# Will this change to a Trainium2 kernel pass its check?

The kernel runs 3 model parts in a row (ast, owsm, falcon3) on the 8 cores of one Trainium2 chip. It is written with Tile and Bass and kept as a source tree under src/, which a build step joins into one file. The check builds it, runs it in the instruction-level simulator with the race detector on, and compares the outputs with a reference. The source before the change passes.

## The change

~~~diff
--- a/src/ast/config.py
+++ b/src/ast/config.py
@@ -1,8 +1,8 @@
 LAYERS, D, KT, FF = 2, 768, 6, 3072
 Q, HALF = 320, 40
 Q_TILES = ((0, 107), (107, 107), (214, 106))
-LOADS = [("a0up5", "a1up1"), ("oqkv", "oo1")]
+LOADS = [("a0up5", "a1up0"), ("a1down3", "out0")]
 EXCHANGES = ["gather_a0", "scatter_a0", "gather_a1", "scatter_a1", "y0"]
 TURN_BANKS, OUT_BANKS, BACK_BANKS, UP_BANKS, BIAS_BANK, WARM_BANK = (4, 5), (0, 1), (4, 5), (2, 3, 6, 7), 7, 6
-WARM_NORM, WARM_GATHER, WARM_SCATTER, WARM_FEED = 10, (7, 17), 6, 5
+WARM_NORM, WARM_GATHER, WARM_SCATTER, WARM_FEED = 10, (7, 13), 6, 5
 
--- a/src/owsm/config.py
+++ b/src/owsm/config.py
@@ -1,7 +1,7 @@
 D, KT, XT = 1024, 8, 6
 TAPS, MERGE_TAPS = 5, 3
 WIN, EDGE = 82, 3
-LOADS = ("mdown0", "up1")
+LOADS = ("mup1", "up2")
 EXCHANGES = ["gather_o", "edges", "scatter_o"]
 TURN_BANKS, UNIT_BANKS, GATE_BANKS, UNIT_TURN_BANKS, BIAS_BANK = (4, 5), (2, 3), (0, 1), (6, 7), 7
 CONV_BANKS, LOC_BANKS, ATT_BANKS, MERGE_BANKS = (0, 1), (2, 3), (4, 5), ((6, 7), (0, 1))
--- a/src/schedule.py
+++ b/src/schedule.py
@@ -30,9 +30,7 @@
     def done(self):
         return self.home, 1, [self.rows[:, :]]
     def store(self, out):
-        for i in range(2):
-            c = slice(self.width // 2 * i, self.width // 2 * (i + 1))
-            self.s.nc.sync.dma_start(out=out[:, c], in_=self.rows[:, c])
+        self.s.nc.sync.dma_start(out=out[:, :], in_=self.rows[:, :], max_dma_last_dim=2048)
 def ast(s):
     marks, x = setup.begin(s), s.a["y_bf"][0:T, 0:768]
     clean, made, hankel = [], [], []
~~~

## Review

The diff changes LOADS in both config files, WARM_GATHER in src/ast/config.py, and the store function in src/schedule.py. Which lines of src/ read LOADS, WARM_GATHER, or call store, and in which files do they lie?

~~~text
$ grep -rnE 'LOADS|WARM_GATHER|\.store\(|def store|max_dma_last_dim' src
src/schedule.py:32:    def store(self, out):
src/schedule.py:71:        y0.store(outs[0])
src/schedule.py:81:        y1.store(outs[1])
src/common/stream.py:34:                lane.start(self.nc.sync.dma_start(out=t[where], in_=src, max_dma_last_dim=SHORT))
src/owsm/config.py:4:LOADS = ("mdown0", "up1")
src/owsm/layer.py:2:from src.owsm.config import LOADS
src/owsm/layer.py:5:    s.stream.allow(LOADS[0], s.exchange.left("gather_o"))
src/owsm/layer.py:19:    s.stream.allow(LOADS[1], s.exchange.left("scatter_o"))
src/ast/config.py:4:LOADS = [("a0up5", "a1up1"), ("oqkv", "oo1")]
src/ast/config.py:7:WARM_NORM, WARM_GATHER, WARM_SCATTER, WARM_FEED = 10, (7, 17), 6, 5
src/ast/layer.py:2:from src.ast.config import LOADS
src/ast/layer.py:5:    s.stream.allow(LOADS[l][0], s.exchange.left(f"gather_a{l}"))
src/ast/layer.py:10:    s.stream.allow(LOADS[l][1], s.exchange.left(f"scatter_a{l}"))
src/ast/project.py:3:from src.ast.config import BIAS_BANK, HALF, KT, Q, WARM_BANK, WARM_GATHER
src/ast/project.py:23:    warm.keep(s, WARM_BANK, WARM_GATHER[l])
~~~

The grep answered that LOADS is read in src/ast/layer.py and src/owsm/layer.py through s.stream.allow, WARM_GATHER at src/ast/project.py line 23, and store at src/schedule.py lines 71 and 81. A dma_start with max_dma_last_dim stands at src/common/stream.py line 34. How does allow treat a name, and what does it make the loads wait for?

~~~text
$ cat -n src/common/stream.py | sed -n '1,60p'
1	from src.common import arena
2	from src.common.order import Loads
3	LANES, SHORT = 3, 2048
4	class Piece:
5	    def __init__(self, name, shape, parts, late=False):
6	        self.name, self.shape, self.parts, self.late = name, shape, parts, late
7	        self.bytes = arena.size(shape, arena.BF)
8	def by_rows(name, src):
9	    k = src.shape[0] // 128
10	    return Piece(name, [128, k, src.shape[1]], [((slice(None), j), src[128 * j:128 * j + 128, :]) for j in range(k)])
11	class Stream:
12	    def __init__(self, tc, sp, pe, touch, pieces):
13	        self.nc, self.sp, self.pe, self.touch, self.pieces = tc.nc, sp, pe, touch, pieces
14	        self.lanes = [Loads(tc, f"lane{i}") for i in range(LANES)]
15	        self.index = {p.name: i for i, p in enumerate(pieces)}
16	        self.next, self.limit, self.gates, self.marks, self.used, self.tile, self.landed = 0, 0, {}, {}, [], {}, {}
17	        at, live = arena.RING, []
18	        for i, p in enumerate(pieces):
19	            if at + p.bytes > arena.END:
20	                at = arena.RING
21	            p.at, at = at, at + p.bytes
22	            p.need = max((j + 1 for j, q in live if q.at < p.at + p.bytes and p.at < q.at + q.bytes), default=0)
23	            live = [(j, q) for j, q in live if j >= p.need] + [(i, p)]
24	    def allow(self, last, *marks):
25	        self.gates[self.limit] = marks
26	        self.limit = self.index[last] + 1
27	        self.run()
28	    def run(self):
29	        while self.next < self.limit and self.pieces[self.next].need <= len(self.used):
30	            p, lane = self.pieces[self.next], self.lanes[self.next % LANES]
31	            self.sp.wait(lane.all(), *self.gates.pop(self.next, ()), *self.used[p.need - 1:p.need] if p.need else ())
32	            t = self.tile[p.name] = self.touch(self.nc.alloc_sbuf_tensor_at("w_" + p.name, p.shape, arena.BF, offset=p.at))
33	            for where, src in p.parts:
34	                lane.start(self.nc.sync.dma_start(out=t[where], in_=src, max_dma_last_dim=SHORT))
35	            self.landed[p.name] = lane.all()
36	            self.next += 1
37	    def get(self, name, *lines):
38	        for line in lines or (self.pe,):
39	            line.wait(self.landed[name])
40	        return self.touch(self.tile[name])
41	    def done(self, name, mark):
42	        last = self.index[name]
43	        for i in range(len(self.used), last + 1):
44	            if i == last or not self.pieces[i].late:
45	                self.marks.setdefault(i, mark)
46	        while len(self.used) in self.marks:
47	            self.used.append(max([self.marks[len(self.used)], *self.used[-1:]], key=lambda m: m[1]))
48	        self.run()
~~~

Lines 24 to 36 of src/common/stream.py showed that allow raises the limit to a named piece and that run issues loads on nc.sync behind one sp.wait on the lane, the gate and the mark of the ring bytes' last user. The grep named src/schedule.py for store. In what order are the pieces listed, and what surrounds the stores and the layers there?

~~~text
$ cat -n src/schedule.py | sed -n '1,80p'
1	from src.ast import config as ast_config
2	from src.ast import layer as ast_layer
3	from src.ast import plan as ast_plan
4	from src.common import setup
5	from src.common.arena import BF, T
6	from src.common.exchange import CORES, Exchange
7	from src.common.section import section
8	from src.common.state import State
9	from src.common.stream import Stream
10	from src.falcon3 import config as falcon_config
11	from src.falcon3 import down, hidden
12	from src.falcon3 import norm as falcon_norm
13	from src.falcon3 import plan as falcon_plan
14	from src.owsm import config as owsm_config
15	from src.owsm import edges
16	from src.owsm import layer as owsm_layer
17	from src.owsm import plan as owsm_plan
18	from src.owsm import positions
19	from src.owsm import taps
20	class Result:
21	    def __init__(self, s, name, width):
22	        self.s, self.name, self.width = s, name, width
23	        self.rows, self.home = s.nc.dram_tensor(name, [640, width], BF), s.tc.alloc_semaphore(name + "_home")
24	    def send(self, after):
25	        self.got, gone = self.s.exchange.gather(self.name, self.rows[:, :], self.s.a["y_bf"][0:T, 0:self.width], "R t d -> S (R t) d", after)
26	        self.s.free.give("y_bf", gone)
27	    def arrive(self):
28	        self.s.pool.wait(self.got)
29	        self.s.nc.gpsimd.drain().then_inc(self.home, 1)
30	    def done(self):
31	        return self.home, 1, [self.rows[:, :]]
32	    def store(self, out):
33	        for i in range(2):
34	            c = slice(self.width // 2 * i, self.width // 2 * (i + 1))
35	            self.s.nc.sync.dma_start(out=out[:, c], in_=self.rows[:, c])
36	def ast(s):
37	    marks, x = setup.begin(s), s.a["y_bf"][0:T, 0:768]
38	    clean, made, hankel = [], [], []
39	    def columns():
40	        for i, c in enumerate(s.cols[1:]):
41	            c.turn(s.ident, ast_config.TURN_BANKS[i])
42	        clean.append(edges.clear(s))
43	    def first():
44	        setup.rest(s)
45	        hankel.append(positions.load(s))
46	    def diagonals(l):
47	        made.append(taps.build(s, l, ast_config.LAYERS))
48	    def bias():
49	        s.toeplitz = positions.flip(s, hankel[0])
50	    def nothing():
51	        pass
52	    for l in range(ast_config.LAYERS):
53	        others = [bias if l else first, nothing if l else columns, lambda: diagonals(l)]
54	        marks = ast_layer.run(s, l, x, marks, others)
55	        x = s.a["x"][0:T, 0:768]
56	    return marks, made[-1], clean[0]
57	def run(tc, ins, outs):
58	    s = State(tc, ins, outs)
59	    nc, a = s.nc, s.a
60	    y0, y1 = Result(s, "y0", 768), Result(s, "y1", 1024)
61	    names = ast_config.EXCHANGES + owsm_config.EXCHANGES + falcon_config.EXCHANGES
62	    shared = [a[n][:] for n in ("hall", "recv", "edges", "fall", "fgot", "fout")] + [y0.rows[:, :], y1.rows[:, :]]
63	    with nc.allow_low_precision("bf16 matmul operands"), tc.collective(replica_groups=CORES, shared_outs=shared, sems=2 * len(names)) as handle:
64	        s.exchange = Exchange(s, handle, names)
65	        pieces = ast_plan.pieces(ins) + owsm_plan.pieces(ins) + falcon_plan.pieces(ins)
66	        s.stream = Stream(tc, s.sp, s.pe, a.touch, pieces)
67	        with section(s, "ast"):
68	            mark, made, clean = ast(s)
69	        with section(s, "owsm", [y0.done()]):
70	            marks = owsm_layer.attention(s, mark, clean, y0)
71	        y0.store(outs[0])
72	        with section(s, "branches"):
73	            mark = owsm_layer.branches(s, *marks, made)
74	        with section(s, "hidden", [y1.done()]):
75	            got = falcon_norm.send(s, mark)
76	            s.stream.allow("fdown3", s.exchange.left("gather_f"))
77	            y1.send([got])
78	            res = down.residual(s, y1.rows, y1.got)
79	            hid = hidden.run(s, falcon_norm.gain(s, got))
80	            y1.arrive()
~~~

Lines 67 to 80 of src/schedule.py showed y0.store after the owsm section that lists y0.done(). Hazards: the reshaped DMA may be refused, the store may lose order against y0.rows, a later limit may issue loads before a gate, or an earlier limit may leave a tile unloaded. How does src/common/section.py use the done list?

~~~text
$ grep -rnE . src/common/section.py
1:from contextlib import contextmanager
2:@contextmanager
3:def section(s, name, others=()):
4:    end, done, s.a.touched = s.tc.alloc_semaphore("end_" + name), {}, {}
5:    with s.tc.tile_critical(name=name, done=done):
6:        yield
7:        lines = (s.pe, s.act, s.dve, s.pool)
8:        for line in lines:
9:            line.eng.drain().then_inc(end, 1)
10:        for sem, value, tensors in others:
11:            done[(sem, value)] = list(tensors)
12:        done[(end, len(lines))] = [t[:] for t in (*s.a.touched.values(), s.a.psum)]
~~~

Line 54 of src/schedule.py calls ast_layer.run, and the grep printed lines 5 and 10 of src/ast/layer.py as the places where LOADS is passed to allow. What calls stand between these limits and the exchanges of a layer?

~~~text
$ cat -n src/ast/layer.py | sed -n '1,60p'
1	from src.ast import attend, feed, norm, output, project
2	from src.ast.config import LOADS
3	def run(s, l, x, after, others):
4	    got = norm.attention(s, l, x, after)
5	    s.stream.allow(LOADS[l][0], s.exchange.left(f"gather_a{l}"))
6	    others[0]()
7	    folded, biases = project.prepare(s, l)
8	    ready = project.keys_and_queries(s, l, got, folded, biases)
9	    arrived = attend.run(s, l, ready, project.relay(s, got))
10	    s.stream.allow(LOADS[l][1], s.exchange.left(f"scatter_a{l}"))
11	    others[1]()
12	    out = output.run(s, l, arrived)
13	    return feed.run(s, l, out, others[2])
~~~

src/common/section.py lines 10 to 12 showed the tensors entered in the section's done dictionary under a semaphore and a count, and src/ast/layer.py lines 5 and 10 place allow after norm.attention and after attend.run. The grep printed lines 5 and 19 of src/owsm/layer.py for the other two limits. What stands between those limits there?

~~~text
$ cat -n src/owsm/layer.py | sed -n '1,60p'
1	from src.owsm import attend, edges, local, merge, mlp, norm, output, project, unit
2	from src.owsm.config import LOADS
3	def attention(s, after, clean, y0):
4	    got, hloc = norm.run(s, after)
5	    s.stream.allow(LOADS[0], s.exchange.left("gather_o"))
6	    x_ready = norm.residual(s, after)
7	    folded, biases = project.prepare(s)
8	    cleared = project.clear(s)
9	    unit_marks, gate = unit.project(s, hloc)
10	    centred = unit.centre(s, unit_marks)
11	    ready = project.keys_and_queries(s, got, folded, biases, cleared)
12	    relayed = project.relay(s, got)
13	    own = unit.turn(s, centred)
14	    edges_got = edges.gather(s, [*own, gate], clean)
15	    y0.send(after)
16	    s.dve.wait(clean, s.toeplitz)
17	    extended = []
18	    arrived = attend.run(s, ready, relayed, {6: lambda: extended.append(edges.extend(s, edges_got))})
19	    s.stream.allow(LOADS[1], s.exchange.left("scatter_o"))
20	    y0.arrive()
21	    return arrived, extended[0], x_ready
22	def branches(s, arrived, extended, x_ready, taps):
23	    loc = local.run(s, extended, taps)
24	    att = output.run(s, arrived)
25	    return mlp.run(s, merge.run(s, att, loc, x_ready))
~~~

The Piece lists built at line 65 of src/schedule.py decide what each LOADS name admits, and src/common/stream.py lines 37 to 48 decide who fetches and releases a piece. Which pieces are listed in which order, and which lines call get, done or left across src/?

~~~text
$ grep -rnE 'by_rows\(|Piece\(|stream\.(get|done|allow)|def left|RING|END\b|late=|for l in range|return .*pieces|stream\.' src
src/schedule.py:52:    for l in range(ast_config.LAYERS):
src/schedule.py:76:            s.stream.allow("fdown3", s.exchange.left("gather_f"))
src/common/arena.py:3:BASE, END = 16512, 229344
src/common/arena.py:22:ATTEND, ATTEND_END = plan([
src/common/arena.py:25:OWSM, OWSM_END = plan([
src/common/arena.py:29:], ATTEND_END)
src/common/arena.py:34:    plan([("fall", [P, C, 8 * T], BF), ("fh", [P, 16, 96], BF), ("fsilu", [P, 2, 384], F32), ("fhid", [P, 8, 96], BF)], ATTEND["hallk"][0]),
src/common/arena.py:37:RING = OWSM_END
src/common/arena.py:38:PLAN = FIXED | ATTEND | OWSM
src/common/arena.py:41:assert FIXED["hidt"][0] + size([P, 1280], F32) <= AT and OVER[-2][1] <= ATTEND_END and OVER[-1][1] <= OWSM_END
src/common/arena.py:45:        self.slab = self.nc.alloc_sbuf_tensor("arena", [P, (END - self.nc.sbuf_base) // 2 - 64], BF)
src/common/stream.py:5:    def __init__(self, name, shape, parts, late=False):
src/common/stream.py:8:def by_rows(name, src):
src/common/stream.py:10:    return Piece(name, [128, k, src.shape[1]], [((slice(None), j), src[128 * j:128 * j + 128, :]) for j in range(k)])
src/common/stream.py:17:        at, live = arena.RING, []
src/common/stream.py:19:            if at + p.bytes > arena.END:
src/common/stream.py:20:                at = arena.RING
src/common/setup.py:12:    s.stream.allow("a0qkv")
src/common/exchange.py:17:    def left(self, name):
src/owsm/output.py:10:    marks = hidden.add_banks(s, ATT_BANKS, 4, lambda k, m: s.stream.get(f"oo{k // 4}")[:, k % 4, 128 * m:128 * m + 128], [recv[:, k, :] for k in range(KT)], n=WIN)
src/owsm/output.py:11:    s.stream.done("oo1", marks[-1])
src/owsm/layer.py:5:    s.stream.allow(LOADS[0], s.exchange.left("gather_o"))
src/owsm/layer.py:19:    s.stream.allow(LOADS[1], s.exchange.left("scatter_o"))
src/owsm/mlp.py:32:    marks = hidden.add_banks(s, UP_BANKS, 4, lambda k, m: s.stream.get(f"mup{k // 2}")[:, k % 2, 128 * m:128 * m + 128], [a["hmine"][:, k, :] for k in range(KT)], ready)
src/owsm/mlp.py:33:    s.stream.done("mup3", marks[-1])
src/owsm/project.py:8:    nc, v, w = s.nc, s.dve, s.stream.get("oqkv", s.pe, s.dve)
src/owsm/project.py:26:    nc, a, pe, w = s.nc, s.a, s.pe, s.stream.get("oqkv")
src/owsm/project.py:59:        (b, j0, n), w = ((6, 0, 4), (7, 4, 1))[i], s.stream.get("oqkv")
src/owsm/project.py:72:            s.stream.done("oqkv", used)
src/owsm/unit.py:10:        return s.stream.get(f"in{k // 2}")[:, k % 2, at:at + n]
src/owsm/unit.py:23:    s.stream.done("in3", marks[-1])
src/owsm/merge.py:31:        w, rhs = s.stream.get(f"{weights}{k // 4}"), lhs[:, k, :]
src/owsm/merge.py:35:                s.stream.done(f"{weights}{k // 4}", s.pe.step(mm))
src/owsm/merge.py:39:    s.stream.done(f"{weights}{order[-1] // 4}", product.mark)
src/owsm/plan.py:6:    return [by_rows(f"{name}{i}", src[rows * i:rows * i + rows, :]) for i in order]
src/owsm/plan.py:9:    return ([Piece("oqkv", [128, 3, 8, 128], qkv, late=True)] + matrix(ins, "in", "in", 256, range(4)) + matrix(ins, "out", "out", 512, range(2))
src/owsm/local.py:22:    marks = hidden.add_banks(s, LOC_BANKS, 4, lambda k, m: s.stream.get(f"out{k // 4}")[:, k % 4, 128 * m:128 * m + 128], [a["gated"][:, k, :] for k in range(KT)], ready, WIN)
src/owsm/local.py:23:    s.stream.done("out1", marks[-1])
src/ast/output.py:7:    wa, wb = s.stream.get(f"a{l}oA"), s.stream.get(f"a{l}oB")
src/ast/output.py:14:    s.stream.done(f"a{l}oB", product.mark)
(63 lines in all)
~~~

The output showed get and done callers and the oqkv Piece marked late at src/owsm/plan.py line 9, but the list was cut at 40 lines, so the piece order stays open. The store hazard comes first: the diff gives a whole-tensor DMA with max_dma_last_dim=2048. What does the library do with that argument, and what does it refuse?

~~~text
$ grep -rnE 'max_dma_last_dim|max_last_dim|def (balance|split|optimize)_?\w*(dma|ap|last)\w*' lib/concourse
(library or docs, not printed)
~~~

The matches lay in compiled stubs, among them balance_dma_aps at lib/concourse/bass_core_rust.pyi line 744 with a default for the argument, and did not show what is refused. The piece order from src/owsm/plan.py lines 6 and 9 is still cut. Do the lists place a1up0, a1down3, out0, mup1 and up2 in rising order, and how does the WARM_GATHER caller's keep act?

~~~text
$ grep -rnE 'matrix\(|by_rows\(|Piece\(|def pieces|def keep|WARM_GATHER|left\(|f"a\{l\}|get\(f?"(up|f|hd|down)|range\([0-9]+\)\)' src
src/schedule.py:76:            s.stream.allow("fdown3", s.exchange.left("gather_f"))
src/common/warm.py:1:def keep(s, bank, n):
src/common/stream.py:8:def by_rows(name, src):
src/common/stream.py:10:    return Piece(name, [128, k, src.shape[1]], [((slice(None), j), src[128 * j:128 * j + 128, :]) for j in range(k)])
src/common/attention.py:11:        self.top, self.exp, self.root, self.turned, self.copied, self.mixed = ([None] * len(tiles) for _ in range(6))
src/common/exchange.py:2:CORES = [list(range(8))]
src/common/exchange.py:17:    def left(self, name):
src/owsm/layer.py:5:    s.stream.allow(LOADS[0], s.exchange.left("gather_o"))
src/owsm/layer.py:19:    s.stream.allow(LOADS[1], s.exchange.left("scatter_o"))
src/owsm/plan.py:4:def matrix(ins, name, key, rows, order):
src/owsm/plan.py:6:    return [by_rows(f"{name}{i}", src[rows * i:rows * i + rows, :]) for i in order]
src/owsm/plan.py:7:def pieces(ins):
src/owsm/plan.py:9:    return ([Piece("oqkv", [128, 3, 8, 128], qkv, late=True)] + matrix(ins, "in", "in", 256, range(4)) + matrix(ins, "out", "out", 512, range(2))
src/owsm/plan.py:10:            + matrix(ins, "oo", "o", 512, range(2)) + matrix(ins, "merge", "merge", 512, (2, 3, 0, 1)) + matrix(ins, "mup", "mup", 256, range(4))
src/owsm/plan.py:11:            + matrix(ins, "mdown", "mdown", 512, range(4)))
src/ast/norm.py:33:            g, b = (s.cols[0].col(f"a{l}{n}_m", 3 * i + k) for n in "gb")
src/ast/config.py:7:WARM_NORM, WARM_GATHER, WARM_SCATTER, WARM_FEED = 10, (7, 17), 6, 5
src/ast/output.py:7:    wa, wb = s.stream.get(f"a{l}oA"), s.stream.get(f"a{l}oB")
src/ast/output.py:8:    product = Product(s, OUT_BANKS, BACK_BANKS, KT, f"a{l}b_o")
src/ast/output.py:14:    s.stream.done(f"a{l}oB", product.mark)
src/ast/layer.py:5:    s.stream.allow(LOADS[l][0], s.exchange.left(f"gather_a{l}"))
src/ast/layer.py:10:    s.stream.allow(LOADS[l][1], s.exchange.left(f"scatter_a{l}"))
src/ast/feed.py:12:        hidden.open_bank(s, b, f"a{l}b_up", 128 * TILES * i, TILES, lambda lo: s.rows.pick(f"a{l}b_up", T, lo))
src/ast/feed.py:18:        return s.stream.get(f"a{l}up{k}")[:, 128 * m:128 * m + 128]
src/ast/feed.py:20:    s.stream.done(f"a{l}up5", marks[-1])
src/ast/feed.py:28:    product, terms = Product(s, OUT_BANKS, BACK_BANKS, KT, f"a{l}b_down"), []
src/ast/feed.py:30:        w, rhs = s.stream.get(f"a{l}down{k // 4}"), a["hidt"][:, k, :]
src/ast/feed.py:36:                s.stream.done(f"a{l}down{k // 4}", s.pe.step(mm))
src/ast/feed.py:40:    s.stream.done(f"a{l}down5", product.mark)
src/ast/project.py:3:from src.ast.config import BIAS_BANK, HALF, KT, Q, WARM_BANK, WARM_GATHER
src/ast/project.py:11:    w = s.stream.get(f"a{l}qkv", s.pe, s.dve)
src/ast/project.py:12:    norm_bias = [s.cols[0].col16(f"a{l}b_a", k) for k in range(KT)]
src/ast/project.py:13:    columns = [(f"a{l}b_{n}", lo, [w[:, k, PART[n] + lo:PART[n] + lo + 128] for k in range(KT)], norm_bias) for n, lo in COLUMNS.values()]
src/ast/project.py:15:    used, row = fold.value_row(s, BIAS_BANK, f"a{l}b_v", [w[:, k, 384:576] for k in range(KT)], norm_bias)
src/ast/project.py:17:    return fold.gains(s, w, w, [s.cols[0].col(f"a{l}g_a", k) for k in range(KT)], [used]), biases
src/ast/project.py:21:    nc, a, pe, w = s.nc, s.a, s.pe, s.stream.get(f"a{l}qkv")
src/ast/project.py:23:    warm.keep(s, WARM_BANK, WARM_GATHER[l])
src/ast/plan.py:4:def pieces(ins):
src/ast/plan.py:8:        out.append(Piece(f"a{l}qkv", [128, KT, 576], parts))
src/ast/plan.py:10:        out.append(Piece(f"a{l}oA", [128, 4, D], [((ALL, g), wo[0:128, g]) for g in range(4)]))
(52 lines in all)
~~~

src/owsm/plan.py lines 9 to 11 list oqkv, in, out, oo, merge, mup, mdown in that order, so out0 precedes mup1; the falcon3 order and keep's body were not shown. Does up2 precede fdown3, what do warm.keep's lines do with n, and which other lines put work or waits on nc.sync that moved loads or the store could block?

~~~text
$ grep -rnE 'range\(n\)|warm\.keep|WARM_BANK|bank\(bank|fdown|"up|up\{i|up\{k|nc\.sync|sp\.(wait|step)|self\.sp\b|s\.sp\b' src
src/schedule.py:35:            self.s.nc.sync.dma_start(out=out[:, c], in_=self.rows[:, c])
src/schedule.py:66:        s.stream = Stream(tc, s.sp, s.pe, a.touch, pieces)
src/schedule.py:76:            s.stream.allow("fdown3", s.exchange.left("gather_f"))
src/schedule.py:83:            s.sp.wait(down.finish(s, down.run(s, hid), res))
src/schedule.py:85:        nc.sync.dma_start(out=outs[2][:, :], in_=a["fout"][0:96].rearrange("t r c -> t (r c)"))
src/common/norm.py:35:        for k in range(n):
src/common/warm.py:5:    for _ in range(n):
src/common/warm.py:6:        mm = s.nc.tensor.matmul(s.a.bank(bank, 512), rows[:, 0:128], rows[:, 0:512], start=True, stop=True)
src/common/stream.py:13:        self.nc, self.sp, self.pe, self.touch, self.pieces = tc.nc, sp, pe, touch, pieces
src/common/stream.py:31:            self.sp.wait(lane.all(), *self.gates.pop(self.next, ()), *self.used[p.need - 1:p.need] if p.need else ())
src/common/stream.py:34:                lane.start(self.nc.sync.dma_start(out=t[where], in_=src, max_dma_last_dim=SHORT))
src/common/setup.py:11:    x.start(nc.sync.dma_start(out=a["y_bf"][0:T, 0:768], in_=ins["ast_x"][:, :]))
src/common/setup.py:19:    s.qrows = Rows(s, "qrows", s.sp, ast_plan.projection_rows(ins) + owsm_plan.projection_rows(ins), consts.fill(s, s.dve, "qrows"))
src/common/setup.py:20:    s.rows = Rows(s, "rows", s.sp, ast_plan.rows(ins) + owsm_plan.rows(ins), consts.fill(s, s.pool, "rows"))
src/common/setup.py:29:    for line in (s.pe, s.pool, s.sp):
src/common/state.py:8:        engines = {"pe": nc.tensor, "act": nc.scalar, "dve": nc.vector, "pool": nc.gpsimd, "sp": nc.sync}
src/common/state.py:9:        self.pe, self.act, self.dve, self.pool, self.sp = (Line(tc, e, n) for n, e in engines.items())
src/common/fold.py:7:    ps = s.a.bank(bank, n)
src/common/fold.py:20:    ps = s.a.bank(bank, n)
src/common/hidden.py:6:        s.nc.tensor.matmul(s.a.bank(bank, tiles * n)[:, n * j:n * j + n], s.rows.row(bias, lo + 128 * j, 128), pick(lo + 128 * j), start=j == 0, stop=False, skip_group_check=True)
src/owsm/norm.py:4:from src.owsm.config import KT, TURN_BANKS, WARM_BANK, WARM_NORM, XT
src/owsm/norm.py:9:    warm.keep(s, WARM_BANK, WARM_NORM)
src/owsm/config.py:4:LOADS = ("mdown0", "up1")
src/owsm/config.py:9:SUM_BANKS, BACK_BANKS, UP_BANKS, WARM_BANK = (2, 3), (4, 5), (0, 1, 6, 7), 4
src/owsm/mlp.py:5:from src.owsm.config import D, KT, TURN_BANKS, UP_BANKS, WARM_BANK, WARM_MLP
src/owsm/mlp.py:30:    warm.keep(s, WARM_BANK, WARM_MLP)
src/owsm/mlp.py:32:    marks = hidden.add_banks(s, UP_BANKS, 4, lambda k, m: s.stream.get(f"mup{k // 2}")[:, k % 2, 128 * m:128 * m + 128], [a["hmine"][:, k, :] for k in range(KT)], ready)
src/owsm/project.py:62:        for j in range(n):
src/owsm/ffn.py:18:        matmul.chain(nc, a.bank(bank + i, 512)[0:T], pairs + [(lhs[:, k, :], s.stream[f"{w}{k // 4}"][:, k % 4, 512 * i:512 * i + 512]) for k in range(16)])
src/owsm/ffn.py:20:    nc.vector.tensor_tensor(x, x, a.bank(bank, 512, 2)[0:T], ALU.add)
src/owsm/ffn.py:30:        bank, w = a.bank(i % 2, 320), s.stream[f"mup{i}"]
src/owsm/positions.py:10:        loads.start(s.nc.sync.dma_start(out=s.a["hankel"][:, h, :], in_=bass.AP(tensor=src.tensor, offset=src.offset, ap=[[1, P], [1, WIDTH]])))
src/ast/norm.py:2:from src.ast.config import D, KT, TURN_BANKS, WARM_BANK, WARM_NORM
src/ast/norm.py:9:        warm.keep(s, WARM_BANK, WARM_NORM)
src/ast/config.py:6:TURN_BANKS, OUT_BANKS, BACK_BANKS, UP_BANKS, BIAS_BANK, WARM_BANK = (4, 5), (0, 1), (4, 5), (2, 3, 6, 7), 7, 6
src/ast/output.py:2:from src.ast.config import BACK_BANKS, KT, OUT_BANKS, WARM_BANK, WARM_SCATTER
src/ast/output.py:9:    warm.keep(s, WARM_BANK, WARM_SCATTER)
src/ast/feed.py:13:    warm.keep(s, TURN_BANKS[0], WARM_FEED)
src/ast/feed.py:18:        return s.stream.get(f"a{l}up{k}")[:, 128 * m:128 * m + 128]
src/ast/project.py:3:from src.ast.config import BIAS_BANK, HALF, KT, Q, WARM_BANK, WARM_GATHER
(55 lines in all)
~~~

src/common/warm.py lines 5 and 6 showed keep issuing n matmuls with start and stop into one bank. nc.sync also carries row loads, hankel and the final store; whether it can block, and whether up2 precedes fdown3, those lines did not show. Where do the falcon3 lines list up and fdown, and what marks does left at src/common/exchange.py line 17 return?

~~~text
$ grep -rnE 'handle|self\.(names|sems|local|sent|gone|out)\b|return (self|\[|\().*(name|local|sent|sem)|fdown|"up"|f"up|falcon_plan|ins\["(f|up|down)|f"\{[a-z]+\}\{' src
src/schedule.py:13:from src.falcon3 import plan as falcon_plan
src/schedule.py:63:    with nc.allow_low_precision("bf16 matmul operands"), tc.collective(replica_groups=CORES, shared_outs=shared, sems=2 * len(names)) as handle:
src/schedule.py:64:        s.exchange = Exchange(s, handle, names)
src/schedule.py:65:        pieces = ast_plan.pieces(ins) + owsm_plan.pieces(ins) + falcon_plan.pieces(ins)
src/schedule.py:76:            s.stream.allow("fdown3", s.exchange.left("gather_f"))
src/common/arena.py:50:        return self.touch(self.t[name])
src/common/arena.py:52:        return self.touched.setdefault(tensor.name, tensor)
src/common/stream.py:40:        return self.touch(self.tile[name])
src/common/order.py:24:    def __init__(self, handle):
src/common/order.py:25:        self.handle, self.sem, self.n = handle, handle.sem, 0
src/common/setup.py:6:from src.falcon3 import plan as falcon_plan
src/common/setup.py:31:    s.cols += [Columns(s, s.act, 1, owsm_plan.columns(ins) + owsm_plan.taps(ins), owsm_plan.BIAS16, 16), Columns(s, s.act, 2, owsm_plan.merge_taps(ins) + falcon_plan.columns(ins))]
src/common/vectors.py:12:        return self.s.a[self.name]
src/common/exchange.py:4:    def __init__(self, s, handle, names):
src/common/exchange.py:5:        self.s, self.cc = s, handle
src/common/exchange.py:6:        self.got = {n: Arrival(handle.sems[2 * i]) for i, n in enumerate(names)}
src/common/exchange.py:7:        self.sent = {n: Arrival(handle.sems[2 * i + 1]) for i, n in enumerate(names)}
src/common/exchange.py:9:        nc, got, sent = self.s.nc, self.got[name], self.sent[name]
src/common/exchange.py:11:        inc = self.cc.remote_dma_broadcast_einops(out, in_, remote_sem=got.handle, local_sem=sent.handle, **how)
src/common/exchange.py:14:        return self._send(name, out, in_, after, {"repeat": pattern})
src/common/exchange.py:16:        return self._send(name, out, in_, after, {"rearrange": pattern})
src/common/exchange.py:18:        return self.sent[name], self.sent[name].n
src/common/exchange.py:20:        self.s.pool.wait(*[(e, e.n) for e in (*self.sent.values(), *self.got.values()) if e.n])
src/owsm/merge.py:31:        w, rhs = s.stream.get(f"{weights}{k // 4}"), lhs[:, k, :]
src/owsm/merge.py:35:                s.stream.done(f"{weights}{k // 4}", s.pe.step(mm))
src/owsm/merge.py:39:    s.stream.done(f"{weights}{order[-1] // 4}", product.mark)
src/owsm/plan.py:6:    return [by_rows(f"{name}{i}", src[rows * i:rows * i + rows, :]) for i in order]
src/owsm/taps.py:9:        mark = s.dve.step(s.nc.vector.tensor_scalar(s.a[tile][:, m * k + j, :], s.a["ident"][:], s.cols[1 if name == "tap" else 2].col(f"{name}{j}", k), None, ALU.mult))
src/owsm/ffn.py:18:        matmul.chain(nc, a.bank(bank + i, 512)[0:T], pairs + [(lhs[:, k, :], s.stream[f"{w}{k // 4}"][:, k % 4, 512 * i:512 * i + 512]) for k in range(16)])
src/ast/plan.py:19:    return [(0, names("up"), FF // 1024, up, 0), (6, names("o"), 1, ins["ast_b_o"][:, :], 0), (8, names("down"), 1, ins["ast_b_down"][:, :], 0)]
src/ast/plan.py:21:    return [(0, names(n), 1, ins["ast_b_" + n][:, :], 192 * i) for i, n in enumerate("qkv")]
src/build.py:48:        self.names, self.modules, self.drop, self.edits, self.strong, self.futures = {}, {}, [], [], set(), []
src/build.py:64:                        self.names[a.asname or a.name] = (n.module, a.name, n.lineno)
src/build.py:68:        self.imports = list(dict.fromkeys([m for m, _, _ in self.names.values()] + list(self.modules.values())))
src/build.py:72:            return self.name, self.prefix + name
src/build.py:73:        if name not in self.names:
src/build.py:75:        module, there, line = self.names[name]
src/build.py:93:            if not local(n.id) and (n.id in self.own or n.id in self.names):
src/falcon3/down.py:10:        w = s.stream.get(f"fdown{k // 2}")
src/falcon3/mlp.py:24:            for bank, n in ((g, "gate"), (u, "up")):
(49 lines in all)
~~~

src/common/exchange.py line 18 returns one exchange's own sent semaphore with its count, so each gate has a separate semaphore; those lines did not show the falcon3 piece order, which stays open. The earlier grep pointed to lib/concourse/bass_core_rust.pyi lines 744 to 749. What does balance_dma_aps say about splitting a contiguous DRAM-to-DRAM copy by max_dma_last_dim?

~~~text
$ cat -n lib/concourse/bass_core_rust.pyi | sed -n '715,785p'
(library or docs, not printed)
~~~

The stub at lines 744 to 753 showed that the argument is an optional integer with a default and showed no refusal rule, so the DMA shape stays open, as does the falcon3 order of up2 and fdown3. 640 rows times 768 or 1024 columns (src/schedule.py lines 23 and 60) can be divided by 2048 without remainder.

## Verdict

1. The change moves four stream limits back and one (up1 to up2) likely forward, cuts WARM_GATHER for layer 1 from 17 to 13, and stores y0 and y1 with one DMA each. 2. Ring bytes: src/common/stream.py line 31 makes every load wait for its lane, any gate and, where a piece reuses ring bytes, the mark of the bytes' last user, whatever the limit. Closed for overwrites as far as those marks were read. 3. Missing tiles: src/ast/layer.py and src/owsm/layer.py raise the limits before the readers. src/owsm/plan.py lines 9 to 11 put oqkv and in before out0, and out, oo, merge and mup0 before mup1; mup2, mup3 and mdown come under up2. Layer 1 down4 and down5 come under out0, raised before feed.run. The falcon3 order of up2 and fdown3 was not read: open, likely rising. 4. Gates: src/common/exchange.py lines 6, 7 and 18 give each exchange its own semaphores and counts; gates stand after the exchange is likely emitted, so a cycle is unlikely. 5. Warm matmuls: src/common/warm.py lines 5 and 6 only repeat the same write; fewer of them likely leave order intact, although bank 6's other users were not opened. 6. Stores: src/common/section.py lines 10 to 12 enter the rows under the home semaphore, before and now alike. The split divides evenly, but its refusal rule was not shown. This open risk weighs most and likely comes out harmless.

Forecast: passes.

## The check

~~~text
tile_stack_ast_owsm_falcon3.py: 44 modules, 1470 lines
Relative error of output 0 in the simulator: 4.431e-03
Relative error of output 1 in the simulator: 5.514e-03
Relative error of output 2 in the simulator: 6.321e-03
1 passed
~~~

## What the pass rests on

The check printed 1 passed, with output errors of 4.431e-03, 5.514e-03 and 6.321e-03, so the open shape and order questions did not stop the kernel. Ring loads that the change moves rest on line 31 of src/common/stream.py. src/common/order.py, imported there at line 2, holds Loads: do Line.wait and lane.all order more than the lane itself?

~~~text
$ cat -n src/common/order.py | sed -n '1,60p'
1	class Line:
2	    def __init__(self, tc, eng, name):
3	        self.eng, self.sem, self.n, self.seen = eng, tc.alloc_semaphore(name), 0, {}
4	    def step(self, inst):
5	        inst.then_inc(self.sem, 1)
6	        self.n += 1
7	        return self, self.n
8	    def last(self):
9	        return self, self.n
10	    def wait(self, *marks):
11	        for by, n in marks:
12	            if n > self.seen.get(by, 0):
13	                self.eng.wait_ge(by.sem, n)
14	                self.seen[by] = n
15	class Loads:
16	    def __init__(self, tc, name):
17	        self.sem, self.n = tc.alloc_semaphore(name), 0
18	    def start(self, dma):
19	        dma.then_inc(self.sem, 16)
20	        self.n += 16
21	    def all(self):
22	        return self, self.n
23	class Arrival:
24	    def __init__(self, handle):
25	        self.handle, self.sem, self.n = handle, handle.sem, 0
26	    def add(self, n):
27	        self.n += n
28	        return self, self.n
29	class Credits:
30	    def __init__(self):
31	        self.users = {}
32	    def take(self, *lines, of):
33	        for name in of:
34	            marks = self.users.pop(name, ())
35	            for line in lines:
36	                line.wait(*marks)
37	    def give(self, name, *marks):
38	        self.users[name] = [*self.users.get(name, ()), *marks]
~~~

The ring wait guards only bytes that two pieces share, so the offsets matter. The earlier grep printed RING, END and the OWSM plan in src/common/arena.py at lines 3, 25 and 37. What sizes are placed ahead of the ring there?

~~~text
$ cat -n src/common/arena.py | sed -n '1,56p'
1	from concourse import mybir
2	BF, F32 = mybir.dt.bfloat16, mybir.dt.float32
3	BASE, END = 16512, 229344
4	P, T, C = 128, 80, 8
5	def size(shape, dtype):
6	    n = 1
7	    for d in shape[1:]:
8	        n *= d
9	    return -(-n * (2 if dtype == BF else 4) // 32) * 32
10	def plan(entries, at):
11	    out = {}
12	    for name, shape, dtype in entries:
13	        out[name] = (at, shape, dtype)
14	        at += size(shape, dtype)
15	    return out, at
16	FIXED, AT = plan([
17	    ("ident", [P, P], BF), ("flip", [P, P], BF), ("cols", [P, 384], F32), ("cols16", [P, 32], BF), ("rows", [P, 1024], BF), ("qrows", [P, 640], BF),
18	    ("stats", [P, 64], F32), ("small", [P, 64], F32), ("roots", [P, 16], BF), ("rootb", [P, 2, 320], BF), ("biases", [P, 16], F32), ("x", [P, 1024], F32), ("y_bf", [P, 1024], BF),
19	    ("xhat", [P, 1024], BF), ("xmine", [P, 8 * T], BF), ("hmine", [P, 8, T], BF), ("yt", [P, 8, T], BF), ("hall", [P, C, 6 * T], BF), ("send", [P, 672], BF),
20	    ("recv", [P, C * 84], BF), ("vrow", [P, 192], BF), ("hidt", [P, 24, T], BF), ("spare", [P, 640], BF),
21	], BASE)
22	ATTEND, ATTEND_END = plan([
23	    ("hallk", [P, 6, C * T], BF), ("qt", [P, 2, 640], BF), ("kt", [P, 2, 640], BF), ("v", [P, 5, 192], BF), ("prob", [P, 3, 640], BF), ("probt", [P, 2, 5, P], BF),
24	], AT)
25	OWSM, OWSM_END = plan([
26	    ("hloc", [P, 8, T], BF), ("aext", [P, 8, 82], BF), ("uext", [P, 8, 86], BF), ("edge", [P, 2, 40], BF), ("edges", [P, 10, 2, 40], BF),
27	    ("valid", [P, 96], BF), ("pick", [P, 2, 96], BF), ("gated", [P, 8, 82], BF), ("pair", [P, 16, 82], BF), ("merged", [P, 16, T], BF),
28	    ("taps", [P, 40, P], BF), ("mtaps", [P, 48, P], BF),
29	], ATTEND_END)
30	OVER = [
31	    plan([("raw", [P, 2, P], F32)], FIXED["hidt"][0]), plan([("u32", [P, 1024], F32)], FIXED["hidt"][0]), plan([("biased", [P, 2, 640], F32)], FIXED["hidt"][0]),
32	    plan([("mixn", [P, 672], BF)], FIXED["send"][0]), plan([("toeplitz", [P, 2, 1152], BF)], OWSM["pair"][0]), plan([("hankel", [P, 2, 1152], BF)], OWSM["mtaps"][0] + 7680),
33	    plan([("stage", [P, 3, P], BF)], OWSM["gated"][0]),
34	    plan([("fall", [P, C, 8 * T], BF), ("fh", [P, 16, 96], BF), ("fsilu", [P, 2, 384], F32), ("fhid", [P, 8, 96], BF)], ATTEND["hallk"][0]),
35	    plan([("fpart", [P, 2048], BF), ("fgot", [P, C, 256], BF), ("fres", [P, 256], BF), ("ffin", [P, 256], BF), ("fout", [P, C, 256], BF)], OWSM["taps"][0]),
36	]
37	RING = OWSM_END
38	PLAN = FIXED | ATTEND | OWSM
39	for over, _ in OVER:
40	    PLAN = PLAN | over
41	assert FIXED["hidt"][0] + size([P, 1280], F32) <= AT and OVER[-2][1] <= ATTEND_END and OVER[-1][1] <= OWSM_END
42	class Arena:
43	    def __init__(self, tc):
44	        self.nc = tc.nc
45	        self.slab = self.nc.alloc_sbuf_tensor("arena", [P, (END - self.nc.sbuf_base) // 2 - 64], BF)
46	        self.psum = self.nc.alloc_psum_tensor("banks", [P, 8, 512], F32)
47	        self.t = {name: self.nc.alloc_sbuf_tensor_at(name, shape, dtype, offset=at) for name, (at, shape, dtype) in PLAN.items()}
48	        self.touched = {}
49	    def __getitem__(self, name):
50	        return self.touch(self.t[name])
51	    def touch(self, tensor):
52	        return self.touched.setdefault(tensor.name, tensor)
53	    def bank(self, b, width, n=1):
54	        return self.psum[:, b:b + n, 0:width] if n > 1 else self.psum[:, b, 0:width]
55	    def bank_bf(self, b, width):
56	        return self.psum[:, b, 0:width // 2].bitcast(BF)
~~~

src/common/order.py lines 10 to 14 showed Line.wait skipping only marks already met, and lines 21 and 22 of it showed lane.all counting the lane alone; src/common/arena.py line 37 starts the ring at OWSM_END. Gates may also cover early layers, so later pieces matter. Which pieces, and in what order, does src/falcon3/plan.py list?

~~~text
$ grep -rnE . src/falcon3/plan.py
1:from src.common.stream import by_rows
2:def pieces(ins):
3:    def rows(name, key, n, i):
4:        return by_rows(f"{name}{i}", ins["falcon3_w_" + key][n * i:n * i + n, :])
5:    out = [rows(n, n, 512, i) for i in range(4) for n in ("gate", "up")]
6:    return out + [rows("fdown", "down", 256, i) for i in range(4)]
7:def columns(ins):
8:    return [(["fg"], ins["falcon3_g_m"][:].rearrange("(k f) -> k f", f=128))]
~~~

Whether a piece overlaps one that is read after its gate depends also on the encoder's own sizes, of which the earlier results showed parts. What sizes and parts does src/ast/plan.py give its pieces?

~~~text
$ grep -rnE . src/ast/plan.py
1:from src.ast.config import D, FF, KT, LAYERS
2:from src.common.stream import Piece, by_rows
3:ALL = slice(None)
4:def pieces(ins):
5:    out = []
6:    for l in range(LAYERS):
7:        parts = [((ALL, ALL, slice(192 * i, 192 * i + 192)), ins["ast_w_" + n][l].rearrange("(k p) n -> p k n", p=128)) for i, n in enumerate("qkv")]
8:        out.append(Piece(f"a{l}qkv", [128, KT, 576], parts))
9:        wo = ins["ast_w_o"][l].rearrange("(g r) n -> r g n", g=4)
10:        out.append(Piece(f"a{l}oA", [128, 4, D], [((ALL, g), wo[0:128, g]) for g in range(4)]))
11:        out.append(Piece(f"a{l}oB", [128, 4, D], [((slice(64, 128), g), wo[128:192, g]) for g in range(4)]))
12:        out += [Piece(f"a{l}up{k}", [128, FF], [(ALL, ins["ast_w_up"][l, 128 * k:128 * k + 128, :])]) for k in range(KT)]
13:        out += [by_rows(f"a{l}down{i}", ins["ast_w_down"][l, 512 * i:512 * i + 512, :]) for i in range(6)]
14:    return out
15:def names(n):
16:    return [f"a{l}b_{n}" for l in range(LAYERS)]
17:def rows(ins):
18:    up = ins["ast_b_up"][:, :].rearrange("l (r f) -> (l r) f", f=1024)
19:    return [(0, names("up"), FF // 1024, up, 0), (6, names("o"), 1, ins["ast_b_o"][:, :], 0), (8, names("down"), 1, ins["ast_b_down"][:, :], 0)]
20:def projection_rows(ins):
21:    return [(0, names(n), 1, ins["ast_b_" + n][:, :], 192 * i) for i, n in enumerate("qkv")]
22:def columns(ins):
23:    return [([f"a{l}{n}" for l in range(LAYERS)], ins["ast_" + n][:, :].rearrange("l (k f) -> (l k) f", f=128)) for n in ("g_a", "b_a", "g_m", "b_m")]
24:BIAS16 = ("a0b_a", LAYERS * KT)
~~~

src/falcon3/plan.py lines 5 and 6 list gate and up in pairs, then fdown, so up2 precedes fdown3 and the order question is closed; src/ast/plan.py lines 8 to 13 gave the encoder's pieces. The merge weights and the gate and up pieces likely share ring bytes. Does the kernel race once SP no longer waits for the bytes' last user?

Line 31 of src/common/stream.py makes SP wait for the mark of the last matmul that reads the ring bytes before a later piece is loaded over them. The change moves the load limits, and up2 in place of up1 admits two more falcon3 pieces behind the scatter_o gate. The gate and the lane wait stay, but neither follows the matmuls of the branches section that read out, oo and merge. Without the wait a load may overwrite weights that PE has yet to read, and nothing orders the two; the run should stop with a data race.

~~~diff
--- a/src/common/stream.py
+++ b/src/common/stream.py
@@ -28,7 +28,7 @@
     def run(self):
         while self.next < self.limit and self.pieces[self.next].need <= len(self.used):
             p, lane = self.pieces[self.next], self.lanes[self.next % LANES]
-            self.sp.wait(lane.all(), *self.gates.pop(self.next, ()), *self.used[p.need - 1:p.need] if p.need else ())
+            self.sp.wait(lane.all(), *self.gates.pop(self.next, ()))
             t = self.tile[p.name] = self.touch(self.nc.alloc_sbuf_tensor_at("w_" + p.name, p.shape, arena.BF, offset=p.at))
             for where, src in p.parts:
                 lane.start(self.nc.sync.dma_start(out=t[where], in_=src, max_dma_last_dim=SHORT))
~~~

The build should pass, and the simulator should then stop with RaceCondition between a weight load on SP and a matmul on PE that reads an older piece in the same ring bytes, likely in the branches section.

~~~text
tile_stack_ast_owsm_falcon3.py: 44 modules, 1470 lines
E   concourse.bass_interp.WorkerRaceCondition: Worker process crashed during simulation: 1 (exit code 1), 2 (exit code 1), 3 (exit code 1), 5 (exit code 1), 6 (exit code 1), 7 (exit code 1)
E   Worker 1 raised bass_rust.RaceCondition: Single-core race (core 0)
E   READ(timed_kernel/w_a1oA_709) without proper synchronization with prior op WRITE(timed_kernel/w_in3_1860) that updates lane1 to 496, but this READ only waited on lane1 >= 288. The prior op is SDMA packets on HWDGE queue of SP (qSPDynamicHW) engines 0,1,2,3,4,5,6,7,8,9,10,11,12,13,14,15 (#109 on engine 0).
E   Prior Instruction I-1861 :  SP DMACopy wait:S[lane1]>=480 out=[dt.bfloat16@timed_kernel/w_in3_1860_set:[[4096, 128], [1024, 2], [1, 1024]]] in=[dt.bfloat16@owsm_w_in_set+1572864:[[2048, 128], [1024, 2], [1, 1024]]] queue=qSPDynamicHW mode=Copy oob_is_err=True cce_op=AluOpType.bypass single_packet=False ant_dge_precooked=True  update:S[lane1]+=16 layer=timed_kernel
E   Current Instruction I-1795 :  PE Matmult wait:S[collective_6_88]>=16 out=[dt.float32@banks_set:[[4096, 128], [1, 80]]] in=[dt.bfloat16@timed_kernel/recv_113_set:[[672, 128], [1, 80]], dt.bfloat16@timed_kernel/w_a1oA_709_set:[[3072, 128], [1, 128]]] start_tensor_calc=False stop_tensor_calc=False tile_size=(128, 128) tile_position=(0, 0)  layer=timed_kernel
E   Prior WRITE AP: PhysicalAccessPattern(ap=[[4096, 128], [1024, 2], [1, 1024]], offset=0, dtype=dt.bfloat16, dynamic_ap_info=None, memref='timed_kernel/w_in3_1860', memsetref='timed_kernel/w_in3_1860_set', shape_register=None, bass_ap=None)
E   Current READ AP: PhysicalAccessPattern(ap=[[3072, 128], [1, 128]], offset=0, dtype=dt.bfloat16, dynamic_ap_info=None, memref='timed_kernel/w_a1oA_709', memsetref='timed_kernel/w_a1oA_709_set', shape_register=None, bass_ap=None)
E   Shadow view of prior WRITE:1150
E   Shadow view of current READ:1156
E   Prior Instruction Traceback:
E     File "test_sim_stack_ast_owsm_falcon3.py", line 1161, in test_tile_stack_ast_owsm_falcon3
E       _rtest()
E     File "test_sim_stack_ast_owsm_falcon3.py", line 867, in test_tile_stack_ast_owsm_falcon3
E       _ret = tile_stack_ast_owsm_falcon3_kernel(tc, ins, outs)
E     File "src/main.py:9, in tile_stack_ast_owsm_falcon3_kernel
E       schedule__run(tc, ins, outs)
E     File "src/schedule.py:66, in schedule__run
E       mark, made, clean = schedule__ast(s)
E     File "src/schedule.py:52, in schedule__ast
E       marks = ast_layer__run(s, l, x, marks, others)
E     File "src/ast/layer.py:12, in ast_layer__run
E       out = ast_output__run(s, l, arrived)
E     File "src/ast/output.py:14, in ast_output__run
E       s.stream.done(f"a{l}oB", product.mark)
E     File "src/common/stream.py:48, in done
E       self.run()
E     File "src/common/stream.py:34, in run
E       lane.start(self.nc.sync.dma_start(out=t[where], in_=src, max_dma_last_dim=common_stream__SHORT))
E   Current Instruction Traceback:
E     File "test_sim_stack_ast_owsm_falcon3.py", line 1161, in test_tile_stack_ast_owsm_falcon3
E       _rtest()
E     File "test_sim_stack_ast_owsm_falcon3.py", line 867, in test_tile_stack_ast_owsm_falcon3
E       _ret = tile_stack_ast_owsm_falcon3_kernel(tc, ins, outs)
E     File "src/main.py:9, in tile_stack_ast_owsm_falcon3_kernel
E       schedule__run(tc, ins, outs)
E     File "src/schedule.py:66, in schedule__run
E       mark, made, clean = schedule__ast(s)
E     File "src/schedule.py:52, in schedule__ast
E       marks = ast_layer__run(s, l, x, marks, others)
E     File "src/ast/layer.py:12, in ast_layer__run
...
E     File "src/common/tokens.py:14, in matmul
E       return self.nc.tensor.matmul(out, lhsT, rhs, start=start, stop=stop, skip_group_check=True)
E   caused by RuntimeError: in instruction I-1795: OpDebugInfo(OpDebugInfoData { op_name: None, tensorizer_id: None, filename: Some("tile_stack_ast_owsm_falcon3.py"), lineno: Some(473), bass_funcname: Some("common_tokens__Product.matmul"), kernel_name: Some("test_tile_stack_ast_owsm_falcon3:timed_kernel"), 
E   (The other workers' errors are in this exception's `raised`, and on stderr.)
1 failed
~~~

## Why

The changed kernel passes. In src/common/stream.py line 31, SP waits for the lane, any gate and, where a piece reuses ring bytes, a `used` mark covering their last user. With only the `used` mark removed, the run stopped with RaceCondition: the SP write of `w_in3`, issued through `stream.done` at src/ast/output.py line 14, was unordered with a PE matmul reading `w_a1oA`. Piece in3 falls under layer 1's second limit before and after the change (oo1, then out0), so the runs isolate this wait, but no single moved limit, nor the single-DMA stores or the smaller WARM_GATHER.

In these runs, the kernel passed under the new limits with the `used` wait in place, and under the new limits without it a ring load raced with a matmul.

Read before the verdict: src/common/stream.py:1-60, src/schedule.py:1-80, src/ast/layer.py:1-60, src/owsm/layer.py:1-60, lib/concourse/bass_core_rust.pyi:715-785.
